# Will this change to a Trainium2 kernel pass its check?

The kernel runs 3 model parts in a row (loftr, citri, dsdec) on the 8 cores of one Trainium2 chip. It is written with Tile and Bass and kept as a source tree under src/, which a build step joins into one file. The check builds it, runs it in the instruction-level simulator with the race detector on, and compares the outputs with a reference. The source before the change passes.

## The change

~~~diff
--- a/src/common/arena.py
+++ b/src/common/arena.py
@@ -14,7 +14,7 @@
     ("ident", [128, 128], BF), ("ones5", [128, 128], BF), ("ones10", [128, 128], BF), ("ones11", [128, 128], BF),
     ("e0", [128, 182], BF), ("edge", [128, 4], F32), ("eps", [128, 2], F32), ("brow", [128, 4, 512], BF),
     ("vr1", [8, 128], BF), ("vr1b", [20, 128], BF), ("vc1", [128, 28], F32), ("vr2", [88, 128], BF), ("vr2b", [57, 128], BF), ("vc2", [128, 145], F32),
-    ("vr3", [32, 128], BF), ("vc3", [128, 32], F32), ("turn", [64, 64], BF), ("gc", [6, 512], BF), ("cs", [64, 2], F32), ("csb", [64, 2], BF),
+    ("vr3", [32, 128], BF), ("vc3", [128, 32], F32), ("turn", [64, 64], BF), ("dbgt", [2, 72], BF), ("gc", [6, 512], BF), ("cs", [64, 2], F32), ("csb", [64, 2], BF),
 ]
 ACT1 = [
     ("x", [128, 2, 512], BF), ("xh", [128, 2, 512], BF), ("st1", [128, 2, 6], F32), ("mv1", [128, 2, 2], F32), ("rs1", [128, 2], F32),
--- a/src/common/exchange.py
+++ b/src/common/exchange.py
@@ -65,4 +65,18 @@
     order = mybir.DependencyInfo(mybir.DependencyClass.Sync, mybir.DependencyReason.DATA)
     k.tc.add_manual_dep(store.ins, send.ins.name, order, reason="behind the send")
     k.tc.no_sync_barrier()
+def debug(k, dbg, loc):
+    pool = k.nc.gpsimd
+    for arm in pool.switch_core_id(n=CHIP_ARMS):
+        rank = arm.logical % 8
+        if rank:
+            pool.remote_sem_update(remote_sem=dbg[rank], local_sem=loc, **target(arm, 0))
+            pool.wait_ge(loc, engines(arm))
+            for j in range(1, 8):
+                pool.nop().then_inc(dbg[j], engines(BY_CORE[j]))
+def debug_wait(k, dbg, engine, e):
+    for j in range(1, 8):
+        engine.wait_ge(dbg[j], engines(BY_CORE[j]))
+        c = 4 * j + 32 * e
+        engine.dma_start(out=k.a.dbgt[:, c:c + 4], in_=k.a.dbgt[:, 64:68]).then_inc(k.small[4], 16)
 
--- a/src/schedule.py
+++ b/src/schedule.py
@@ -15,7 +15,7 @@
     return k.tc.tile_critical(name=f"section{i}", done=done)
 def first(k):
     with section(k, 0, "01234567", "ident ones5 ones10 ones11 e0 eps edge x vr1 vr1b brow vc1 xh st1 mv1 rs1 hT neg ek kk vv qT sn sd wk wv wq wo "
-                 "vr2 vr2b vc2 gl vr3 gc csb", (0, 4, k.a.ssend[:])):
+                 "vr2 vr2b vc2 gl vr3 gc csb dbgt", (0, 4, k.a.ssend[:])):
         load.start(k)
         n = consts.fixed(k, START)
         k.nc.tensor.wait_ge(k.dve, 1)
@@ -35,13 +35,20 @@
         n = consts.means(k, n)
         n = state.blank(k, n)
         consts.warm(k, 3, 24)
+        k.nc.vector.memset(k.a.dbgt[:], 0.0).then_inc(k.dve, 1)
+        n = n._replace(dve=n.dve + 1)
+        k.dbg = [[k.tc.alloc_semaphore(f"dbg{e}_{j}", fresh=True) for j in range(8)] for e in range(2)]
+        k.loc = [k.tc.alloc_semaphore(f"dloc{e}") for e in range(2)]
+        k.nc.gpsimd.wait_ge(k.mark[0], 4)
+        exchange.debug(k, k.dbg[0], k.loc[0])
         close(k, n, k.fin[0])
     return n
 def second(k, n):
     a = k.a
     with section(k, 1, "01234567", "ident e0 ones5 ones10 eps edge sall sn sd qT neg mixT x brow wo x1b mu1 c1 c1q rs2 h2 gb1 vc1 vc2 diag wmup hid1 wmdown wup "
-                 "wdown wsq wex y0c y0o vr3 vc3 csb cs turn ub mu2 c2 c2q rs3 gb2 hid2 wq3 wkv wuk lat0 lat1 lat2 lat3 lat4 lat5 rot qs qpad latz PT",
+                 "wdown wsq wex y0c y0o vr3 vc3 csb cs turn ub mu2 c2 c2q rs3 gb2 hid2 wq3 wkv wuk lat0 lat1 lat2 lat3 lat4 lat5 rot qs qpad latz PT dbgt",
                  (11, 1, a.h3[:])):
+        exchange.debug_wait(k, k.dbg[0], k.nc.sync, 0)
         stream.behind(k, 1)
         n = load3.columns(k, n)
         n = mlp.bias(k, n)
@@ -79,9 +86,12 @@
         close(k, n, k.fin[7])
     k.tc.no_sync_barrier()
     ffn.parts(k, n)
-    with section(k, 8, "01234567", "ident ones5 y0o vc2 hid2 precv wdown yT ysum ysb wsq wuk wukT lat0 lat1 lat2 latT", (1, 3, a.e2s[:])):
+    with section(k, 8, "01234567", "ident ones5 y0o vc2 hid2 precv wdown yT ysum ysb wsq wuk wukT lat0 lat1 lat2 latT dbgt", (1, 3, a.e2s[:])):
         n = ffn.down(k, n)
         n = gate.squeeze(k, n, k.mark[1])
+        k.nc.gpsimd.wait_ge(k.mark[1], 3)
+        exchange.debug(k, k.dbg[1], k.loc[1])
+        exchange.debug_wait(k, k.dbg[1], k.nc.sync, 1)
         n = cache.keys(k, n)
         n = cache.latents(k, n, 0, ((3, 5, 7), (4, 6, 1)), ((k.act, n.act), (k.dve, n.dve)))
         consts.warm(k, 0, 20)
~~~

## Review

The change adds a debug exchange, two arrays of semaphores named dbg, and a tile dbgt, and nothing has been read yet. This look opens src/common/exchange.py to find what target, engines, BY_CORE and CHIP_ARMS are and how the existing exchange uses remote_sem_update. How does the existing sender order its updates?

~~~text
$ cat -n src/common/exchange.py | sed -n '1,70p'
1	from concourse import mybir
2	from concourse.libnrt import ArmIdentity
3	from concourse.replica_groups import get_dma_mask_from_physical
4	CHIP_ARMS = 128
5	EVERY = [list(range(8))]
6	def broadcast(tc, *moves):
7	    with tc.collective(replica_groups=EVERY, shared_outs=[dst for dst, _, _ in moves], sems=len(moves)) as cc:
8	        incs = [cc.remote_dma_broadcast_einops(dst, src, remote_sem=recv, **pattern) for (dst, src, pattern), recv in zip(moves, cc.sems)]
9	        for (dst, _, _), recv, inc in zip(moves, cc.sems, incs):
10	            cc.wait_inc(recv, inc, acquire=[dst])
11	        return cc.last_trigger
12	GATHER = dict(repeat="R p f -> S p R f")
13	ARMS = 128
14	EVERY = [list(range(8))]
15	def broadcast(tc, *moves):
16	    with tc.collective(replica_groups=EVERY, shared_outs=[dst for dst, _, _ in moves], sems=len(moves)) as cc:
17	        incs = [cc.remote_dma_broadcast_einops(dst, src, remote_sem=recv, **pattern) for (dst, src, pattern), recv in zip(moves, cc.sems)]
18	        for (dst, _, _), recv, inc in zip(moves, cc.sems, incs):
19	            cc.wait_inc(recv, inc, acquire=[dst])
20	        return cc.last_trigger
21	GATHER = dict(repeat="R p f -> S p R f")
22	def target(arm, rank, arms):
23	    pa = arms[arm.logical - arm.logical % 8 + rank]
24	    return dict(pid=pa.pnc, routing_id=pa.rid, dma_engine_mask=get_dma_mask_from_physical(arm.pa.phys, pa.phys))
25	ARMS = [ArmIdentity(k, n=CHIP_ARMS) for k in range(CHIP_ARMS)]
26	BY_CORE = {arm.logical: arm for arm in ARMS}
27	def target(arm, rank):
28	    pa = BY_CORE[arm.logical - arm.logical % 8 + rank].pa
29	    return dict(pid=pa.pnc, routing_id=pa.rid, dma_engine_mask=get_dma_mask_from_physical(arm.pa.phys, pa.phys))
30	def engines(arm, rank=0):
31	    return bin(target(arm, rank)["dma_engine_mask"]).count("1")
32	def arrivals(count):
33	    (total,) = {sum(engines(BY_CORE[c + r]) for r in range(1, 8)) for c in range(0, CHIP_ARMS, 8)}
34	    return total * count
35	def to_rank0(k, places, ready, far, sent, ends=()):
36	    pool = k.nc.gpsimd
37	    for arm in pool.switch_core_id(n=CHIP_ARMS):
38	        rank = arm.logical % 8
39	        if rank:
40	            for sem, value in ready:
41	                pool.wait_ge(sem, value)
42	            for dst, src in places[rank]:
43	                pool.remote_dma(dst, src, remote_sem=far, local_sem=sent, **target(arm, 0))
44	            pool.nop().then_inc(far, arrivals(len(places[rank])))
45	            for sem, count in ends:
46	                pool.wait_ge(sem, engines(arm) * count)
47	def to_partner(k, credit, ready, count, dst, src, there):
48	    pool = k.nc.gpsimd
49	    for arm in pool.switch_core_id(n=CHIP_ARMS):
50	        other = target(arm, arm.logical % 8 ^ 1)
51	        assert engines(arm, arm.logical % 8 ^ 1) == 16
52	        if credit:
53	            pool.remote_sem_update(remote_sem=credit, local_sem=k.sent[3], **other)
54	            pool.wait_ge(credit, 16)
55	        pool.wait_ge(ready, count)
56	        pool.remote_dma(dst, src, remote_sem=there, local_sem=k.sent[3], **other)
57	def landed(k, every, far, count, own, mark):
58	    sp = k.nc.sync
59	    sp.clobber_nop([sp.lower_ap(every[:, :])])
60	    for sem, value in ((far, arrivals(count)), own):
61	        sp.wait_ge(sem, value)
62	    sp.nop().then_inc(mark, 1)
63	def store(k, every, out, send):
64	    store = k.nc.sync.dma_start(out=out[:, :], in_=every[:, :], cond=k.nc.sync.partition_id() == 0, max_dma_last_dim=512)
65	    order = mybir.DependencyInfo(mybir.DependencyClass.Sync, mybir.DependencyReason.DATA)
66	    k.tc.add_manual_dep(store.ins, send.ins.name, order, reason="behind the send")
67	    k.tc.no_sync_barrier()
~~~

The same first question holds for the schedule, where the change puts the new calls and new waits on mark semaphores. This look opens src/schedule.py from its start. In which order do the sections run, and what do the arguments of section, close, fin and mark mean there?

~~~text
$ cat -n src/schedule.py | sed -n '1,80p'
1	from src.citri import conv, ffn, gate
2	from src.citri import load as load2
3	from src.citri import norm as norm2
4	from src.citri import out as out2
5	from src.common import consts, exchange, softmax, stream
6	from src.common.kernel import CLOSERS, START, close
7	from src.dsdec import attend, cache, final, latent
8	from src.dsdec import ffn as ffn3
9	from src.dsdec import load as load3
10	from src.dsdec import query as query3
11	from src.dsdec.config import SCALE
12	from src.loftr import kv, load, mlp, norm, oproj, out, query, state
13	def section(k, i, banks, names, *ready, rows=None):
14	    done = {(k.fin[i], CLOSERS): k.a.pick(names, banks) + ([rows[:, :]] if rows else [])} | {(k.mark[m], value): [tensor] for m, value, tensor in ready}
15	    return k.tc.tile_critical(name=f"section{i}", done=done)
16	def first(k):
17	    with section(k, 0, "01234567", "ident ones5 ones10 ones11 e0 eps edge x vr1 vr1b brow vc1 xh st1 mv1 rs1 hT neg ek kk vv qT sn sd wk wv wq wo "
18	                 "vr2 vr2b vc2 gl vr3 gc csb", (0, 4, k.a.ssend[:])):
19	        load.start(k)
20	        n = consts.fixed(k, START)
21	        k.nc.tensor.wait_ge(k.dve, 1)
22	        consts.warm(k, 3, 60)
23	        n = h = norm.first(k, n)
24	        n = p = kv.project(k, n, 0, h)
25	        n = h = norm.second(k, n)
26	        n = kv.counts(k, n)
27	        n = kv.activate(k, n, 0, p.pe)
28	        n = p = kv.project(k, n, 1, h)
29	        n = kv.activate(k, n, 1, p.pe)
30	        n = kv.state(k, n, k.mark[0])
31	        n = query.project(k, n)
32	        n = load2.taps(k, n)
33	        n = load2.columns(k, n)
34	        n = load.columns(k, n)
35	        n = consts.means(k, n)
36	        n = state.blank(k, n)
37	        consts.warm(k, 3, 24)
38	        close(k, n, k.fin[0])
39	    return n
40	def second(k, n):
41	    a = k.a
42	    with section(k, 1, "01234567", "ident e0 ones5 ones10 eps edge sall sn sd qT neg mixT x brow wo x1b mu1 c1 c1q rs2 h2 gb1 vc1 vc2 diag wmup hid1 wmdown wup "
43	                 "wdown wsq wex y0c y0o vr3 vc3 csb cs turn ub mu2 c2 c2q rs3 gb2 hid2 wq3 wkv wuk lat0 lat1 lat2 lat3 lat4 lat5 rot qs qpad latz PT",
44	                 (11, 1, a.h3[:])):
45	        stream.behind(k, 1)
46	        n = load3.columns(k, n)
47	        n = mlp.bias(k, n)
48	        n = norm2.bias(k, n)
49	        n = conv.diagonals(k, n, range(8))
50	        n = state.total(k, n)
51	        n = query.mix(k, n)
52	        n = o = oproj.run(k, n)
53	        n = mlp.norm(k, n)
54	        n = mlp.up(k, n)
55	        n = load3.turn(k, n)
56	        n = mlp.down(k, n)
57	        stream.run(k, load.WMUP, load.weights(k, "w_mup", "w_mdown"))
58	        stream.run(k, load2.WUP, load2.second(k, o.pe))
59	        n = conv.edges(k, n)
60	        load3.latent(k)
61	        n = c = conv.run(k, n)
62	        n = r = out.turn(k, n)
63	        n = load3.blank(k, n)
64	        n = norm2.run(k, n, c.pe)
65	        k.nc.vector.wait_ge(k.dve, n.dve)
66	        k.nc.vector.nop().then_inc(k.mark[11], 1)
67	        n = ffn.up(k, n, True)
68	        stream.run(k, load3.WQ, load3.second(k))
69	        close(k, n, k.fin[1])
70	    k.tc.no_sync_barrier()
71	    return n, r
72	def half(k, n, r):
73	    a = k.a
74	    ffn.pair(k)
75	    with section(k, 7, "01234567", "y0r gb2 h3p hidp psend wup wdown"):
76	        n = ffn.up(k, n, False)
77	        n = out.copy(k, n, r.pe)
78	        n = ffn.partial(k, n)
79	        close(k, n, k.fin[7])
80	    k.tc.no_sync_barrier()
~~~

In exchange.py lines 35-46 each nonzero rank sends, then increments far by arrivals on its own core. schedule.py line 14 makes done a map from pairs of a semaphore and a value to lists of tensors. Hazards: dbg counts, the wait on loc, dbgt's place, small[4] counts. CLOSERS and close are imported from src/common/kernel.py at line 6. How does that file allocate the semaphores, and what does close wait for?

~~~text
$ cat -n src/common/kernel.py | sed -n '1,70p'
1	from collections import namedtuple
2	from src.common.arena import Arena
3	from src.common.ops import BF
4	Counts = namedtuple("Counts", "pe act dve pool")
5	START = Counts(0, 0, 0, 0)
6	RING = 8
7	class Kernel:
8	    def __init__(self, tc, ins, outs):
9	        self.tc, self.nc, self.ins, self.outs = tc, tc.nc, ins, outs
10	        self.a = Arena(tc.nc)
11	        self.pe, self.act, self.dve, self.pool = (tc.alloc_semaphore(f"at_{n}") for n in Counts._fields)
12	        self.ring = [tc.alloc_semaphore(f"ring{i}") for i in range(RING)]
13	        self.go = tc.alloc_semaphore("go")
14	        self.small = [tc.alloc_semaphore(f"small{i}") for i in range(13)]
15	        self.fin = [tc.alloc_semaphore(f"fin{i}") for i in range(10)]
16	        self.far = [tc.alloc_semaphore(f"far{i}", fresh=True) for i in range(3)]
17	        self.sent = [tc.alloc_semaphore(f"sent{i}") for i in range(4)]
18	        self.credit, *self.pair = (tc.alloc_semaphore(f"pair{i}", fresh=True) for i in range(3))
19	        self.own = [tc.alloc_semaphore(f"own{i}") for i in range(2)]
20	        self.y0 = tc.nc.dram_tensor("y0_every", [1280, 512], BF)
21	        self.y1 = tc.nc.dram_tensor("y1_every", [1024, 1024], BF)
22	        self.mark = [tc.alloc_semaphore(f"mark{i}") for i in range(14)]
23	def close(k, n, fin):
24	    nc = k.nc
25	    for engine, sem, count in ((nc.tensor, k.pe, n.pe), (nc.scalar, k.act, n.act), (nc.vector, k.dve, n.dve), (nc.gpsimd, k.pool, n.pool)):
26	        engine.wait_ge(sem, count)
27	        engine.nop().then_inc(fin, 1)
28	CLOSERS = 4
~~~

kernel.py lines 11-22 allocate the semaphores, with fresh=True on far, credit and pair, while close waits on four engine counts. The debug transfers add 16 each to small[4]. Where in src are small, loc or mark[0] and mark[1] waited on or incremented?

~~~text
$ grep -rnE 'small\[|small\b|mark\[[01]\]|\bloc\b' src
src/citri/load.py:9:    consts.rows(k.nc.sync, k.small[1], k.a.vr2, [k.ins["citri_taps0"]])
src/citri/load.py:10:    consts.rows(k.nc.sync, k.small[2], k.a.vr2b, [k.ins["citri_" + v] for v in ("g_a0", "b_a0", "b_up0", "b_down0", "b_sq0", "b_ex0", "ls0")])
src/citri/load.py:12:    k.nc.tensor.wait_ge(k.small[1], 16)
src/citri/load.py:16:    k.nc.tensor.wait_ge(k.small[2], 112)
src/schedule.py:30:        n = kv.state(k, n, k.mark[0])
src/schedule.py:84:        n = gate.squeeze(k, n, k.mark[1])
src/schedule.py:119:        n = latent.run(k, n, k.small[10])
src/schedule.py:134:        n = attend.context(k, n, k.small[10])
src/common/consts.py:32:    engine.dma_start(out=k.a.edge[:], in_=masks[bass.ds(pid, 1), :, :].rearrange("o p f -> (o p) f")).then_inc(k.small[4], 16)
src/common/kernel.py:14:        self.small = [tc.alloc_semaphore(f"small{i}") for i in range(13)]
src/loftr/norm.py:7:    nc.vector.wait_ge(k.small[5 + t], (16, 48)[t])
src/loftr/norm.py:38:    nc.tensor.wait_ge(k.small[0], 32)
src/loftr/query.py:8:    nc.tensor.wait_ge(k.small[7], 96)
src/loftr/kv.py:7:    for i, (w, sem, bank) in enumerate(((a.wk, k.small[8], KEYS[t]), (a.wv, k.small[9], VALUES[t]))):
src/loftr/kv.py:18:    k.nc.vector.wait_ge(k.small[4], 16)
src/loftr/kv.py:34:    nc.scalar.wait_ge(k.small[4], 16)
src/loftr/load.py:15:        sp.dma_start(out=a.x[first:first + n, tile, :], in_=x[bass.ds(at, n), :]).then_inc(k.small[5 + tile], 16)
src/loftr/load.py:16:    sp.nop().then_inc(k.small[11], 1)
src/loftr/load.py:18:    consts.rows(act, k.small[0], a.vr1, [ins["loftr_g_a"], ins["loftr_b_a"]])
src/loftr/load.py:20:    for i, (sem, w, b) in enumerate(((k.small[8], "w_k", "b_k"), (k.small[9], "w_v", "b_v"))):
src/loftr/load.py:21:        act.wait_ge(k.small[11], i)
src/loftr/load.py:27:    bias(sp, k.small[7], 2, "b_q")
src/loftr/load.py:28:    bias(sp, k.small[7], 3, "b_o")
src/loftr/load.py:29:    consts.rows(sp, k.small[7], a.vr1b, [ins["loftr_" + v] for v in ("g_m", "b_m", "b_mup", "b_mdown")])
src/loftr/load.py:30:    sp.wait_ge(k.small[9], 32)
src/loftr/load.py:35:    k.nc.tensor.wait_ge(k.small[7], 96)
src/dsdec/query.py:37:    nc.tensor.wait_ge(k.small[12], 16)
src/dsdec/load.py:6:    consts.rows(sp, k.small[3], a.vr3, [ins["dsdec_g_a"], ins["dsdec_g_m"]])
src/dsdec/load.py:7:    sp.dma_start(out=a.gc[:], in_=ins["dsdec_g_c"].rearrange("(o c) -> o c", o=1).broadcast_to([6, 512])).then_inc(k.small[3], 16)
src/dsdec/load.py:10:            sp.dma_start(out=a.csb[32 * h:32 * h + 32, i:i + 1], in_=ins[name].rearrange("o c -> c o")).then_inc(k.small[3], 16)
src/dsdec/load.py:12:    k.nc.tensor.wait_ge(k.small[3], 112)
src/dsdec/load.py:20:    nc.vector.wait_ge(k.small[3], 112)
src/dsdec/load.py:48:    k.nc.scalar.dma_start(out=k.a.wkv[:], in_=k.ins["dsdec_w_kv"].rearrange("(b p) c -> p b c", p=128)).then_inc(k.small[12], 16)
~~~

The grep over src shows literal waits on small[4] at kv.py lines 18 and 34, both for 16, which the transfer at consts.py line 32 feeds. No listed line waits for the debug transfers' increments. Hazard next: dbgt adds bytes in arena.py. How does that file place tiles, and who lies next to dbgt?

~~~text
$ cat -n src/common/arena.py | sed -n '1,80p'
1	from src.common.ops import BF, F32
2	BASE, END = 16640, 229344
3	BANKS = 8
4	def lay(base, *items):
5	    out = {}
6	    for name, shape, dtype in items:
7	        size = 4 if dtype == F32 else 2
8	        for n in shape[1:]:
9	            size *= n
10	        out[name] = (base, shape, dtype)
11	        base += -(-size // 32) * 32
12	    return out, base
13	CONST = [
14	    ("ident", [128, 128], BF), ("ones5", [128, 128], BF), ("ones10", [128, 128], BF), ("ones11", [128, 128], BF),
15	    ("e0", [128, 182], BF), ("edge", [128, 4], F32), ("eps", [128, 2], F32), ("brow", [128, 4, 512], BF),
16	    ("vr1", [8, 128], BF), ("vr1b", [20, 128], BF), ("vc1", [128, 28], F32), ("vr2", [88, 128], BF), ("vr2b", [57, 128], BF), ("vc2", [128, 145], F32),
17	    ("vr3", [32, 128], BF), ("vc3", [128, 32], F32), ("turn", [64, 64], BF), ("gc", [6, 512], BF), ("cs", [64, 2], F32), ("csb", [64, 2], BF),
18	]
19	ACT1 = [
20	    ("x", [128, 2, 512], BF), ("xh", [128, 2, 512], BF), ("st1", [128, 2, 6], F32), ("mv1", [128, 2, 2], F32), ("rs1", [128, 2], F32),
21	    ("hT", [128, 4, 182], BF), ("neg", [128, 2, 512], F32), ("ek", [128, 2, 512], BF), ("kk", [128, 2, 512], BF), ("vv", [128, 2, 4, 129], BF),
22	    ("ssend", [128, 4, 65], BF), ("sall", [128, 8, 260], BF), ("sn", [128, 4, 128], BF), ("sd", [128, 4, 128], BF),
23	    ("qT", [128, 4, 182], BF), ("mixT", [128, 4, 182], BF), ("x1b", [128, 4, 182], BF), ("c1", [128, 4, 182], BF), ("c1q", [128, 4, 182], BF),
24	    ("mu1", [128, 182], F32), ("rs2", [128, 182], F32), ("h2", [128, 4, 183], BF), ("gb1", [128, 8], F32), ("hid1", [128, 8, 182], BF),
25	]
26	KEEP = [("y0c", [128, 4, 182], BF), ("y0o", [128, 4, 160], BF), ("y0r", [128, 2, 512], BF)]
27	ACT2 = [
28	    ("ub", [128, 8, 128], BF), ("c2", [128, 8, 128], BF), ("c2q", [128, 8, 128], BF), ("mu2", [128, 128], F32), ("rs3", [128, 128], F32), ("h3", [128, 8, 129], BF), ("gb2", [128, 8], F32), ("h3p", [128, 8, 129], BF),
29	    ("hid2", [128, 8, 128], BF), ("hidp", [128, 8, 128], BF), ("precv", [128, 8, 128], BF), ("yT", [128, 8, 128], BF), ("ysum", [128, 8], F32), ("ysb", [128, 8], BF),
30	    ("e2s", [128, 73], BF), ("e2r", [128, 8, 73], BF), ("sq", [128, 4], F32), ("sqb", [128, 1], BF), ("gl", [128, 3, 8], F32),
31	    ("y1T", [128, 8, 128], BF), ("y1r", [128, 1024], BF),
32	]
33	ACT3 = [
34	    ("x3f", [128, 8, 48], F32), ("x3", [128, 8, 48], BF), ("x3q", [128, 8, 48], BF), ("xg", [128, 16, 48], BF), ("r3", [128, 48], F32), ("r3c", [48, 1], F32),
35	    ("qn", [128, 2, 48], BF), ("qr", [64, 2, 48], BF), ("qs", [128, 8, 10, 6], BF), ("qall", [128, 8, 10, 6], BF), ("qpad", [128, 5, 6, 32], BF),
36	    ("kvs", [48, 72], BF), ("kvall", [6, 8, 72], BF), ("latn", [6, 576], BF), ("lsq", [6, 4], F32), ("latz", [128, 6, 512], BF), ("krt", [64, 6], BF),
37	    ("P", [96, 2, 513], BF), ("smx", [96, 2, 8], F32), ("PT", [128, 2, 5, 96], BF), ("ctxT", [128, 4, 96], BF),
38	    ("y2T", [128, 16, 48], BF), ("y2r", [48, 2048], BF), ("rotT", [64, 6, 513], BF),
39	]
40	PSEND = [("psend", [128, 8, 128], BF)]
41	ACT3B = [
42	    ("mixs", [128, 16, 6], BF), ("mixall", [128, 8, 96], BF), ("os", [128, 2, 48], BF), ("oall", [128, 8, 96], BF),
43	    ("xn", [128, 16, 48], F32), ("xnq", [128, 16, 48], BF), ("xg2", [128, 16, 48], BF), ("r4", [128, 48], F32),
44	    ("gt", [128, 3, 48], F32), ("tt", [128, 3, 48], F32), ("ut", [128, 3, 48], F32), ("hid3", [128, 3, 48], BF), ("fs", [128, 96], BF),
45	]
46	W1 = [("wk", [128, 4, 512], BF), ("wv", [128, 4, 512], BF), ("wq", [128, 4, 512], BF), ("wo", [128, 4, 512], BF)]
47	W1B = [("wdown", [128, 8, 1024], BF)]
48	W1C = [("wo3", [128, 16, 256], BF), ("hidall", [128, 8, 144], BF), ("fall", [128, 8, 96], BF)]
49	W2 = [("wmup", [128, 4, 1024], BF), ("wmdown", [128, 8, 512], BF)]
50	W2B = [("wgate", [128, 16, 384], BF)]
51	W3 = [("wup", [128, 8, 1024], BF)]
52	W3B = [(f"wuv{b}", [128, 2048], BF) for b in range(4)]
53	W4 = [("wupg", [128, 16, 384], BF)]
54	DIAG = [("diag", [128, 8, 11, 128], BF)]
55	DIAGB = [("latT", [128, 6, 4, 513], BF)]
56	OWN = [("wq3", [128, 16, 384], BF), ("wsq", [128, 8, 128], BF), ("wex", [128, 1024], BF), *((f"lat{b}", [128, 4, 512], BF) for b in range(6)), ("rot", [128, 6, 4, 64], BF),
57	       ("wkv", [128, 16, 72], BF), ("wuk", [128, 4, 2, 128], BF), ("wukT", [128, 2, 512], BF)]
58	LATE = [("wdown3", [128, 24, 256], BF)]
59	def plan():
60	    spots, marks = {}, {}
61	    def put(mark, base, items, room=None):
62	        got, end = lay(base, *items)
63	        assert room is None or end <= base + room, (mark, end - base, room)
64	        spots.update(got)
65	        marks[mark] = end
66	        return end
67	    a = put("const", BASE, CONST)
68	    b = max(put("act1", a, ACT1), put("act3", a, ACT3))
69	    put("psend", a, PSEND)
70	    c = put("keep", b, KEEP)
71	    d = put("act2", c, ACT2)
72	    put("act3b", c, ACT3B, 12832)
73	    e = put("w1", d, W1)
74	    put("w1b", d, W1B, e - d)
75	    put("w1c", d, W1C, e - d)
76	    f = put("w2", e, W2)
77	    put("w2b", e, W2B, f - e)
78	    h = put("w3", f, W3)
79	    put("w3b", f, W3B, h - f)
80	    f = put("w4", h, W4)
~~~

arena.py line 67 puts CONST at 16640, so dbgt (72 entries times 2 bytes, 144, rounded by line 11 to 160) moves every later region by 160 bytes. act1, act3 and psend overlay each other after const. Does plan compare the end with 229344, and are later bases rounded?

~~~text
$ cat -n src/common/arena.py | sed -n '80,125p'
80	    f = put("w4", h, W4)
81	    g = max(put("diag", f, DIAG), put("diagb", f, DIAGB))
82	    put("own", g, OWN)
83	    put("late", g, LATE, 12288)
84	    return spots, marks
85	class Arena:
86	    def __init__(self, nc):
87	        spots, marks = plan()
88	        0 and print({k: v - BASE for k, v in marks.items()}, "room", END - BASE)
89	        self.slab = nc.alloc_sbuf_tensor("slab", [128, (END - BASE) // 2 - 64], BF)
90	        for name, (offset, shape, dtype) in spots.items():
91	            setattr(self, name, nc.alloc_sbuf_tensor_at(name, shape, dtype, offset=offset))
92	        self.lat, self.wuv = [getattr(self, f"lat{b}") for b in range(6)], [getattr(self, f"wuv{b}") for b in range(4)]
93	        self.bank = [nc.alloc_psum_tensor(f"bank{i}", [128, 512], F32) for i in range(BANKS)]
94	    def pick(self, names, banks):
95	        return [getattr(self, n)[:] for n in names.split()] + [self.bank[int(b)][:] for b in banks]
96	    def f32(self, i):
97	        return self.bank[i][:]
98	    def bf(self, i):
99	        return self.bank[i][:].bitcast(BF)
~~~

arena.py lines 67-84 overlay nothing on const, and lay rounds 144 bytes to 160, a multiple of 32, so later bases keep their rounding. Summing lines 14-57 gives OWN ending 211424 past BASE, plus 160 is 211584, under 229344-16640-128=212576. How does tile_critical treat done, entry waits and unfinished transfers?

~~~text
$ grep -rnE tile_critical docs
(library or docs, not printed)
~~~

The grep points to docs/trainium-docs/programming-models/02-tile.md: line 86 concerns DMAs whose one signal goes to a semaphore of the kernel's own, such as a DMA begun in a critical section that has no wait for it, lines 118-140 concern critical sections, without done and with it. What do lines 82-161 demand about entry waits, semaphores met by several increments, and transfers unfinished at the end of a section?

~~~text
$ cat -n docs/trainium-docs/programming-models/02-tile.md | sed -n '82,161p'
(library or docs, not printed)
~~~

02-tile.md lines 118-161 describe critical sections without and with done, and say that under done part of the ordering is Tile's work and part the kernel's. Which duties fall on the kernel for signals between cores, in the items that follow?

~~~text
$ cat -n docs/trainium-docs/programming-models/02-tile.md | sed -n '162,200p'
(library or docs, not printed)
~~~

For a section with done, 02-tile.md line 169 leaves to the kernel's body the wait for a DMA on an unlisted semaphore, and line 174 asks for a handshake there to order what other cores increment, as such increments are not held back until the count of the section before is complete. Open hazard: the small[4] increments are waited for by no debug line. Does the unchanged source always wait for its transfers to the full count? Where are sent, own and credit waited on?

~~~text
$ grep -rnE 'sent\[|own\[|ends|k\.credit|to_partner|to_rank0|sem_clear|free_semaphores' src
src/citri/ffn.py:8:        exchange.to_partner(k, k.credit, k.mark[11], 1, k.a.h3p[:], k.a.h3[:], k.pair[0])
src/citri/ffn.py:13:        exchange.to_partner(k, None, k.act, n.act, k.a.precv[:], k.a.psend[:], k.pair[1])
src/citri/ffn.py:51:            ins = nc.tensor.matmul(out, a.wdown[:, i, o * 128:o * 128 + 128], a.hidp[:, i, :], start=i == 0, stop=i == 7)
src/citri/ffn.py:61:            ins = nc.tensor.matmul(out, a.wdown[:, i, o * 128:o * 128 + 128], a.hid2[:, i, :], start=i == 0, stop=i == 7)
src/citri/load.py:6:    return [*((a.wup[:, 4 * i:4 * i + 4, :], up[:, 4 * i:4 * i + 4, :], ()) for i in range(2)), (a.wdown[:], down, ((k.pe, o),)),
src/citri/out.py:20:    exchange.to_rank0(k, places(k, every), (), far, sent)
src/schedule.py:147:        out.send(k, k.y0, k.far[0], k.sent[0])
src/schedule.py:153:        out2.send(k, k.y1, k.far[1], k.sent[1])
src/schedule.py:157:        out.keep(k, k.y0, k.own[0])
src/schedule.py:158:        exchange.landed(k, k.y0, k.far[0], 3, (k.own[0], 48), k.mark[8])
src/schedule.py:163:        out2.keep(k, k.y1, k.own[1])
src/schedule.py:164:        exchange.landed(k, k.y1, k.far[1], 2, (k.own[1], 32), k.mark[9])
src/schedule.py:179:        k.nc.gpsimd.wait_ge(k.sent[3], 48)
src/common/consts.py:27:        own[first + before:first + count - after] = 1
src/common/consts.py:28:    table[:, :, 0], table[:, :, 1] = own[:128], own[128:]
src/common/exchange.py:35:def to_rank0(k, places, ready, far, sent, ends=()):
src/common/exchange.py:45:            for sem, count in ends:
src/common/exchange.py:47:def to_partner(k, credit, ready, count, dst, src, there):
src/common/exchange.py:53:            pool.remote_sem_update(remote_sem=credit, local_sem=k.sent[3], **other)
src/common/exchange.py:56:        pool.remote_dma(dst, src, remote_sem=there, local_sem=k.sent[3], **other)
src/loftr/mlp.py:55:            ins = nc.tensor.matmul(out, a.wmdown[:, i, o * 128:o * 128 + 128], a.hid1[:, i, :], start=False, stop=i == 7, skip_group_check=True)
src/loftr/out.py:20:    exchange.to_rank0(k, places(k, every), (), far, sent)
src/dsdec/final.py:8:    exchange.to_rank0(k, places, ((k.dve, n.dve),), k.far[2], k.sent[2], list(zip(k.sent, (3, 2, 1))))
~~~

final.py line 8 ends with waits on sent[0], sent[1] and sent[2], and schedule.py line 179 waits sent[3] to 48, so the unchanged source collects these completions before the context closes. Does a library line name the final clear of a context's semaphores and what it requires of transfers still incrementing them?

~~~text
$ grep -rnE '(in flight|increment|unfinished|outstanding|waited).{0,80}(sem_clear|clears? (the|its|a|this) (semaphore|id|sem)|range.?clear|context closes)|(sem_clear|range.?clear|context closes|cleared at).{0,80}(in flight|increment|unfinished|race|waited)' lib/concourse
(library or docs, not printed)
~~~

The grep pointed to rdh_allgather.py line 444, a comment saying a drain keeps the closing clear from racing the last send. It bears on the unwaited small[4] transfers of the debug. Which wait does that library kernel place there, and on which semaphore?

~~~text
$ cat -n lib/concourse/kernels/custom_comms/rdh_allgather.py | sed -n '434,458p'
(library or docs, not printed)
~~~

rdh_allgather.py lines 444-445 wait on send_sem so that a closing clear cannot race the last send. The debug transfers have no such wait on small[4]. The number of free semaphore ids and the detector's rule on clears stay unread, so both weigh as open. Does the changed kernel pass the check, or does the unordered small[4] clear end it?

## Verdict

1. The change adds dbgt, sixteen fresh dbg semaphores, two loc semaphores, signals to rank 0 and fourteen SP transfers on small[4].
2. Memory: arena.py lines 13-18 keep dbgt in const, which plan overlays with nothing. OWN ends at 211424 + 160 = 211584, below 212576. Closed.
3. Bytes: destinations are columns 4-31 and 36-63, the source 64-67. They are disjoint, and the memset precedes fin[0] through n.dve in close. Closed.
4. Counts: rank j alone raises rank 0's dbg[j], and other ranks raise their own. Pool waits for loc in full. The waits at kv.py lines 18 and 34 on small[4] precede fin[0], so the added increments likely cannot meet them.
5. Open: the number of semaphore ids was not read; a refusal weighs less.
6. Weightiest: small[4] gets 2 x 7 x 16 = 224 more increments that no wait collects. close waits on four engine counts, and 02-tile.md line 169 leaves to the body of a section with done the wait for a DMA on an unlisted semaphore. final.py line 8 and schedule.py line 179 collect sent before the end. The clear at context close is likely unordered with these increments, a semaphore race; the detector's rule was not read.

Forecast: semaphore race.

## The check

~~~text
tile_stack_loftr_citri_dsdec.py: 34 modules, 1519 lines
E   concourse.bass_interp.WorkerRaceCondition: Worker process crashed during simulation: 2 (exit code 1), 3 (exit code 1), 4 (exit code 1), 5 (exit code 1), 6 (exit code 1), 7 (exit code 1), 8 (exit code 1)
E   Worker 2 raised bass_rust.SemaphoreRace: Pool (I-8613) clears semaphore 118:small4 from 240 to 0 but is not ordered after these increments of it, which may then land after it:
E     SP (I-1738) (incremented it to 32)
E     SP (I-1740) (incremented it to 48)
E     SP (I-1742) (incremented it to 64)
E     SP (I-1744) (incremented it to 80)
E     SP (I-1746) (incremented it to 96)
E     SP (I-1748) (incremented it to 112)
E     SP (I-1750) (incremented it to 128)
E     SP (I-4913) (incremented it to 144)
E     SP (I-4915) (incremented it to 160)
E     SP (I-4917) (incremented it to 176)
E     SP (I-4919) (incremented it to 192)
E     SP (I-4921) (incremented it to 208)
E     SP (I-4923) (incremented it to 224)
E     SP (I-4925) (incremented it to 240)
E   (The other workers' errors are in this exception's `raised`, and on stderr.)
1 failed
~~~

## Finding the cause

The run answered that the changed kernel fails: Pool clears small4 from 240 while fourteen SP increments, 32 to 240, are unordered with it. The number of semaphore ids is no longer open, since this build was not refused. Does one Pool wait for 240, beside the existing wait on sent[3] in section 6, order the clear behind these increments?

SemaphoreRace on worker 2: Pool (I-8613) clears small4 from 240 to 0, not ordered after fourteen SP increments. In the change, debug_wait in src/common/exchange.py starts seven transfers per call, each with then_inc(k.small[4], 16); section 1 makes the first call and section 8 the second. The transfer at consts.py line 32 brings small[4] to 16, the first seven bring it to 128, the others to 240. The waits at kv.py lines 18 and 34 ask for 16, so they cover the first transfer at most. close in kernel.py waits on four engine counts, and schedule.py line 179 on sent[3]; neither sees small[4] above 16. The line that set it off is the dma_start in debug_wait, whose completions nothing collects before the context's clear.

~~~diff
--- a/src/schedule.py
+++ b/src/schedule.py
@@ -187,6 +187,7 @@
         n = d = ffn3.down(k, n)
         final.send(k, d)
         k.nc.gpsimd.wait_ge(k.sent[3], 48)
+        k.nc.gpsimd.wait_ge(k.small[4], 240)
         n = final.total(k, n)
         close(k, n, k.fin[6])
     k.nc.scalar.dma_start(out=k.outs[2][:, :], in_=k.a.y2r[:])
~~~

The small4 clear is likely ordered after all fifteen transfers, since Pool waits for 16 + 7 x 16 + 7 x 16 = 240 and then clears. The check likely passes; the remaining risk is another unordered clear, hidden until now by this first report.

~~~text
tile_stack_loftr_citri_dsdec.py: 34 modules, 1520 lines
Relative error of output 0 in the simulator: 2.718e-03
Relative error of output 1 in the simulator: 3.220e-03
Relative error of output 2 in the simulator: 4.538e-03
1 passed
~~~

## Why

In src/common/exchange.py, debug_wait starts seven SP transfers per call on dbgt, each raising small[4] by 16. With the edge transfer in consts.py, the calls in sections 1 and 8 bring it to 16 + 112 + 112 = 240, while the waits in kv.py ask for 16. The first run ended in a SemaphoreRace on worker 2: Pool clears small4 from 240 to 0, not ordered after the fourteen debug increments. The patch added one line to src/schedule.py, a Pool wait for small[4] at 240 in section 6, and that run passed with the debug transfers kept. Here small[4] held where a wait asked for its full total, 16 in the source before the change and 240 after the patch, and failed where transfers raised it to 240 while its waits asked for 16.

Read before the verdict: src/common/exchange.py:1-70, src/schedule.py:1-80, src/common/kernel.py:1-70, src/common/arena.py:1-80, src/common/arena.py:80-125, docs/trainium-docs/programming-models/02-tile.md:82-161, docs/trainium-docs/programming-models/02-tile.md:162-200, lib/concourse/kernels/custom_comms/rdh_allgather.py:434-458.
